# Will this change to a Trainium2 kernel pass its check?

The kernel runs 3 model parts in a row (pythia1b, helium, granmoe) on the 8 cores of one Trainium2 chip. It is written with Tile and Bass and kept as a source tree under src/, which a build step joins into one file. The check builds it, runs it in the instruction-level simulator with the race detector on, and compares the outputs with a reference. The source before the change passes.

## The change

~~~diff
--- a/src/helium/down.py
+++ b/src/helium/down.py
@@ -39,4 +39,5 @@
                 finish(k, s, e, nc.scalar, made.bank(e), made.out(e), done, aside)
     s.frees(done, *p.w_down, *p.hid)
     made.close()
+    return aside
 
--- a/src/pythia1b/plan.py
+++ b/src/pythia1b/plan.py
@@ -48,8 +48,8 @@
         self.y = [a("late", 6144 + 3072 * j, f"y{j}", [P, 8, HALF], BF, (0, 9)) for j in range(2)]
         self.own = [[a("small", 6144 + 768 * (1 - h) + 384 * j, f"own{h}{j}", shape, BF, (5, 11)) for j in range(2)] for h, shape in enumerate(([P, 2, Q], [P, HALF]))]
         self.seen = a("const", 1824, "seen", [1, 16], BF, (0, 1))
-        self.acc = [a("early", 29824, "acc0", [P, 4, HALF], F32, (10, 10)), a("early", 56320, "acc1", [P, 4, HALF], F32, (6, 6))]
-        self.first_rows = a("small", 384, "first_rows", [Q, 1, 256], BF, (10, 11))
+        self.acc = [a("early", 29824, "acc0", [P, 4, HALF], F32, (9, 10)), a("early", 56320, "acc1", [P, 4, HALF], F32, (6, 6))]
+        self.first_rows = a("small", 384, "first_rows", [Q, 1, 256], BF, (9, 11))
         self.rows = [a("mlp", 20480, "rows01", [Q, 8, 256], BF, (10, 11)), a("small", 8448, "rows1", [Q, 2, 1, 256], BF, (6, 11))]
         self.all_first_rows = k.nc.dram_tensor("all_first_rows", [Q, 8, 256], BF)
         self.late_rows = k.nc.dram_tensor("late_rows", [Q, 2, 8, 256], BF)
--- a/src/schedule.py
+++ b/src/schedule.py
@@ -108,29 +108,30 @@
         def odd_rows():
             gains.extend(helium_norm.gains(k, s, 1))
             totals.append(helium_norm.squares(k, s, 1, totals[0]))
-        between = {4: lambda _: early_tile(k, s, 0),
-                   5: lambda _: early_tile(k, s, 1),
-                   6: lambda _: early_tile(k, s, 2),
-                   7: lambda _: (odd_rows(), early_tile(k, s, 3)),
-                   9: lambda _: totals.append(helium_norm.root(k, s, totals[1])),
+        between = {4: lambda _: (early_tile(k, s, 0), early_tile(k, s, 1)),
+                   5: lambda _: early_tile(k, s, 2),
+                   6: lambda _: (early_tile(k, s, 3), early_tile(k, s, 4)),
+                   7: lambda _: (odd_rows(), early_tile(k, s, 5)),
+                   8: lambda _: early_tile(k, s, 6),
+                   9: lambda _: (totals.append(helium_norm.root(k, s, totals[1])), early_tile(k, s, 7)),
                    10: lambda _: rows.turn(k, s, p.own[LATE], (0, 1), p.rows[LATE], p.rows[LATE][:, :, 0]),
-                   11: lambda mark: (output.zeros(k, s, mark), early_tile(k, s, 4)),
-                   12: lambda _: early_tile(k, s, 5)}
+                   11: lambda mark: output.zeros(k, s, mark)}
         made = gate.products(k, s, gains, between)
         gate.finish(k, s, made, totals[2])
         nc.scalar.preload_act_table(ACT.Sqrt)
+    k.x.scatter_parts(p.recv[EARLY][0][:], p.part[EARLY][0][:])
     rows.send(k, p.late_rows, p.rows[LATE])
     with Section(k) as s:
-        down.early(k, s, 0, range(6, 8))
-    k.x.scatter_parts(p.recv[EARLY][0][:], p.part[EARLY][0][:])
-    with Section(k) as s:
         down.early(k, s, 1, range(4))
-        helium_down.grid(k, s)
+        fold.early_on_dve(k, s, 0)
+        wait(nc.sync, helium_down.grid(k, s))
+        rows.turn_half(k, s, p.own[EARLY][0], p.first_rows, nc.scalar)
     k.x.scatter_parts(k.he.recv24[:], k.he.part24[:])
+    rows.send_half(k, p.all_first_rows, p.first_rows)
+    rows.store(k, [ENG.SP], rows.both(nc.sync, [p.rows[LATE]], p.late_rows, k.outs[0][192:384, :]))
     with Section(k) as s:
         helium_down.tiles(k, s, (8, 10), (nc.scalar,))
         turned = keys.pairs(k, s, range(6))
-        fold.early_on_dve(k, s, 0)
         helium_down.tiles(k, s, (12, 14), (nc.scalar,))
         turned += keys.pairs(k, s, range(6, 12))
         helium_down.tiles(k, s, (9,))
@@ -156,7 +157,6 @@
     scalar = k.nc.scalar
     granmoe_project.seen(k)
     with Section(k) as s:
-        rows.turn_half(k, s, p.own[EARLY][0], p.first_rows, scalar)
         down.early(k, s, 1, (4,))
         h, squared = granmoe_norm.rows(k, s)
         wait(k.nc.sync, h)
@@ -167,9 +167,9 @@
         new, marks = granmoe_project.turn(k, s, there)
         folded = helium_fold.tile_on_dve(k, s, 0)
         down.early(k, s, 1, (7,))
-    rows.send_half(k, p.all_first_rows, p.first_rows)
     k.x.scatter_parts(p.recv[EARLY][1][:], p.part[EARLY][1][:])
-    rows.store(k, [ENG.SP], rows.both(k.nc.sync, [p.rows[LATE]], p.late_rows, out[0][192:384, :]))
+    rows.store(k, [ENG.SP], [(k.nc.sync, p.first_rows[:, 0], out[0][0:96, 0:256]),
+                            (k.nc.sync, p.all_first_rows[:, 1:8].rearrange("p r f -> p (r f)"), out[0][0:96, 256:])])
     with Section(k) as s:
         powers = granmoe_scores.emit(k, s, turned, *marks)
         rows.turn(k, s, he.own, (0,), he.rows[0], he.rows[0][:, :, 0], folded, engine=scalar)
@@ -188,8 +188,6 @@
         output.project(k, s, there)
     rows.send(k, he.all_rows[:, :, :, 128:256], he.rows[1])
     output.send(k)
-    rows.store(k, [ENG.SP], [(k.nc.sync, p.first_rows[:, 0], out[0][0:96, 0:256]),
-                            (k.nc.sync, p.all_first_rows[:, 1:8].rearrange("p r f -> p (r f)"), out[0][0:96, 256:])])
     with Section(k) as s:
         folded = fold.early(k, s, 1)
         warm.fill(k, s, 5)
~~~

## Review

The diff moves the folding, turning and sending of the first early rows in src/schedule.py ahead of the helium tiles. This look starts from that hunk: which sections, sends and waits surround the moved calls?

~~~text
$ cat -n src/schedule.py | sed -n '84,163p'
84	    p = k.py
85	    with Section(k) as s:
86	        first = up.product(k, s, EARLY, 0)
87	        fold.late(k, s, 0)
88	        up.finish(k, s, EARLY, 0, *first)
89	        up.tiles(k, s, EARLY, (1, 2, 3))
90	        fold.late(k, s, 1)
91	    for j in range(2):
92	        k.x.gather_tiles(p.y[j][:], p.own[LATE][j][:])
93	def helium(k):
94	    nc, p = k.nc, k.py
95	    with Section(k) as s:
96	        more = [(k, s, EARLY, f, *up.product(k, s, EARLY, f)) for f in range(4, 8)]
97	        done, gains = more[-1][-1], []
98	        for which, rest in ((range(0, 2), more[:3]), (range(2, 4), more[3:]), (range(4, 8), [])):
99	            gains += helium_norm.gains(k, s, 0, which)
100	            for one in rest:
101	                up.finish(*one)
102	        odd_weights(k, s, gains[0], done)
103	        nc.scalar.preload_act_table(ACT.Sqrt)
104	        wait(nc.scalar, done)
105	        totals = [helium_norm.squares(k, s, 0)]
106	        keys.pad(k, s)
107	        k.stream.run(s, granmoe_load.cache(k, "k", 6) + granmoe_load.projections(k) + granmoe_load.cache(k, "v", 6))
108	        def odd_rows():
109	            gains.extend(helium_norm.gains(k, s, 1))
110	            totals.append(helium_norm.squares(k, s, 1, totals[0]))
111	        between = {4: lambda _: early_tile(k, s, 0),
112	                   5: lambda _: early_tile(k, s, 1),
113	                   6: lambda _: early_tile(k, s, 2),
114	                   7: lambda _: (odd_rows(), early_tile(k, s, 3)),
115	                   9: lambda _: totals.append(helium_norm.root(k, s, totals[1])),
116	                   10: lambda _: rows.turn(k, s, p.own[LATE], (0, 1), p.rows[LATE], p.rows[LATE][:, :, 0]),
117	                   11: lambda mark: (output.zeros(k, s, mark), early_tile(k, s, 4)),
118	                   12: lambda _: early_tile(k, s, 5)}
119	        made = gate.products(k, s, gains, between)
120	        gate.finish(k, s, made, totals[2])
121	        nc.scalar.preload_act_table(ACT.Sqrt)
122	    rows.send(k, p.late_rows, p.rows[LATE])
123	    with Section(k) as s:
124	        down.early(k, s, 0, range(6, 8))
125	    k.x.scatter_parts(p.recv[EARLY][0][:], p.part[EARLY][0][:])
126	    with Section(k) as s:
127	        down.early(k, s, 1, range(4))
128	        helium_down.grid(k, s)
129	    k.x.scatter_parts(k.he.recv24[:], k.he.part24[:])
130	    with Section(k) as s:
131	        helium_down.tiles(k, s, (8, 10), (nc.scalar,))
132	        turned = keys.pairs(k, s, range(6))
133	        fold.early_on_dve(k, s, 0)
134	        helium_down.tiles(k, s, (12, 14), (nc.scalar,))
135	        turned += keys.pairs(k, s, range(6, 12))
136	        helium_down.tiles(k, s, (9,))
137	        helium_fold.last_rows(k, s)
138	    k.x.send(k.gr.y1[:], k.he.own24[:], repeat="R p t -> S p R t")
139	    k.x.scatter_parts(k.he.recv[0][:], k.he.part[0][:])
140	    with Section(k) as s:
141	        helium_down.tiles(k, s, range(11, 16, 2))
142	    k.x.scatter_parts(k.he.recv[1][:], k.he.part[1][:])
143	    return turned
144	def early_tile(k, s, j):
145	    wait(k.nc.tensor, k.mark["hid", EARLY, 7])
146	    down.early(k, s, 0, (j,))
147	def odd_weights(k, s, here, up_done):
148	    wait(k.nc.sync, here)
149	    marks = k.stream.run(s, helium_load.gate_up(k, 1))
150	    for half in range(2):
151	        k.mark["weights", 8 + 4 * half] = marks[2 * half:2 * half + 2]
152	    wait(k.nc.sync, up_done)
153	    k.stream.run(s, helium_load.down(k) + granmoe_load.output(k))
154	def granmoe(k, turned):
155	    p, he, out = k.py, k.he, k.outs
156	    scalar = k.nc.scalar
157	    granmoe_project.seen(k)
158	    with Section(k) as s:
159	        rows.turn_half(k, s, p.own[EARLY][0], p.first_rows, scalar)
160	        down.early(k, s, 1, (4,))
161	        h, squared = granmoe_norm.rows(k, s)
162	        wait(k.nc.sync, h)
163	        down.early(k, s, 1, (5,))
~~~

Lines 122 to 143 and 157 to 162 showed the surroundings: sections with scatter_parts and sends between them, first_rows formerly turned in granmoe. From the names in the hunk, what does rows.py order on, and on which queues and engines do turn_half, both and store run?

~~~text
$ cat -n src/common/rows.py | sed -n '1,75p'
1	from src.common import evacuate, transpose
2	from src.common.names import P
3	Q = 96
4	def turn_half(k, s, own, rows, engine, *marks):
5	    bank = k.banks.next(s)
6	    done = transpose.into(k, bank, [(bank.b[0:Q, P * j:P * (j + 1)], own[:, j]) for j in range(2)], P, *marks)
7	    s.frees(evacuate.copy(k, engine, bank, done, rows[:, 0], bank.b[0:Q, 0:2 * P]), rows)
8	    s.frees(done, own)
9	def send_half(k, dst, src):
10	    k.x.send_home([dst[:, :, :]], lambda r: [(dst[:, r], src[:, 0])])
11	def turn(k, s, own, which, rows, out, *marks, engine=None):
12	    nc, n = k.nc, len(which)
13	    bank = k.banks.next(s)
14	    pairs = [(bank.b[0:Q, P * (n * t + i):P * (n * t + i + 1)], own[j][:, Q * t:Q * (t + 1)]) for t in range(2) for i, j in enumerate(which)]
15	    done = transpose.into(k, bank, pairs, P, *marks)
16	    src = bank.b[0:Q, 0:2 * P * n].rearrange("p (t f) -> p t f", t=2)
17	    there = evacuate.copy(k, engine or nc.vector, bank, done, out, src)
18	    s.frees(done, *(own[j] for j in which))
19	    s.frees(there, rows)
20	def send(k, dst, src):
21	    k.x.send_home([dst[:, :, :, :]], lambda r: [(dst[:, t, r, :], src[:, t, 0, :]) for t in range(2)])
22	def store(k, engines, stores):
23	    for _ in k.x.at_home(*engines):
24	        for queue, rows, out in stores:
25	            if len(rows.shape) == 3 and len(out.shape) == 2:
26	                out = out.rearrange("(t p) n -> p t n", p=Q)
27	            queue.dma_start(out=out, in_=rows)
28	def both(queue, own, rows, out):
29	    n = own[0].shape[-1]
30	    mine = [(queue, t[:, :, 0], out[:, n * i:n * (i + 1)]) for i, t in enumerate(own)]
31	    return [*mine, (queue, rows[:, :, 1:8].rearrange("p t r f -> p t (r f)"), out[:, n * len(own):])]
~~~

The same hunk in src/schedule.py moves fold.early_on_dve and the plan file gives new intervals to acc0 and first_rows. This look opens src/pythia1b/plan.py: which tiles lie near acc0 and first_rows?

~~~text
$ cat -n src/pythia1b/plan.py | sed -n '1,75p'
1	from src.common.names import BF, F32, P
2	from src.pythia1b.config import FF_TILES, HALF, K, Q, ROWS
3	class Plan:
4	    def __init__(self, k):
5	        a = k.arena.place
6	        self.w_k = a("early", 0, "w_k", [P, K, 256], BF, (0, 2))
7	        self.w_q = a("early", 8192, "w_q", [P, K, 256], BF, (0, 2))
8	        self.w_v = a("early", 16384, "w_v", [P, K, 256], BF, (0, 2))
9	        self.x = [a("early", 24576 + 4096 * i, f"x{i}", [P, 2048], BF, (0, 1)) for i in range(3)]
10	        self.xt = a("early", 36864, "xt", [P, K, ROWS], BF, (1, 2))
11	        self.ha = a("early", 49152, "ha", [P, K, ROWS + 2], BF, (1, 2))
12	        self.hm = a("hm", 0, "hm", [P, K, ROWS + 2], BF, (1, 6))
13	        self.w_o = a("mlp", 0, "w_o", [P, 2, 2048], BF, (0, 10))
14	        self.w_up = [a("mlp", 8192 * (1 + i), f"w_up{i}", [P, 4, 1024], BF, (0, 6)) for i in range(4)]
15	        self.w_down = [a("mlp", 8192 * (5 + i), f"w_down{i}", [P, 2, 2048], BF, (0, 10)) for i in range(4)]
16	        self.stats = a("att", 14208, "stats", [P, 2, 4, 6], F32, (1, 2))
17	        self.sums = a("att", 14400, "sums", [P, 2], F32, (1, 2))
18	        self.junk = a("att", 5376, "junk", [P, 2048], BF, (1, 1))
19	        self.mv = a("att", 14496, "mv", [P, 2, 3], F32, (1, 2))
20	        self.var = a("att", 14528, "var", [P, 2, 2], F32, (1, 2))
21	        self.split = a("att", 14560, "split", [P, 2, 2, 3], BF, (1, 2))
22	        self.mean = a("part", 6144, "mean_bc", [P, ROWS], F32, (2, 8))
23	        self.root = a("part", 7680, "root_bc", [P, ROWS], F32, (2, 8))
24	        self.tmp = [a("part", 9216 + 1536 * i, f"tmp{i}", [P, ROWS], F32, (2, 2)) for i in range(2)]
25	        self.pre = [a("part", 9216 + 768 * i, f"pre{i}", [P, HALF], F32, (3, 8)) for i in range(4)]
26	        self.folded = a("const", 1632, "folded", [P, 14, 2], F32, (2, 6))
27	        self.up_bias = a("const", 1760, "up_bias", [P, FF_TILES, 2], F32, (2, 6))
28	        self.soft = a("const", 1536, "soft", [Q, 4, 4], F32, (3, 4))
29	        self.bias = a("const", 1600, "bias_od", [P, 2], F32, (0, 11))
30	        self.xc = a("att", 2304, "xc", [P, 3, 256], BF, (1, 6))
31	        self.angle_rows = a("att", 1536, "angle_rows", [Q, 2, P], BF, (0, 1))
32	        self.angles = a("part", 2048, "angles", [Q, 4, 4, 32], BF, (0, 2))
33	        self.xct = a("att", 0, "xct", [P, 2, ROWS], BF, (0, 11))
34	        self.cos = a("att", 3840, "cos", [64, ROWS], BF, (0, 2))
35	        self.sin = a("att", 4608, "sin", [64, ROWS], BF, (0, 2))
36	        self.k = a("att", 5376, "k", [P, 2, ROWS], BF, (2, 4))
37	        self.q = a("att", 6912, "q", [P, 2, ROWS], BF, (2, 4))
38	        self.v = a("att", 8448, "v", [P, 3, 256], BF, (2, 4))
39	        self.vt = a("part", 0, "vt", [P, 2, ROWS], BF, (2, 4))
40	        self.turn = a("att", 9984, "turn", [64, 2, ROWS], F32, (2, 2))
41	        self.p = [a("att", 9984 + 768 * i, f"p{i}", [Q, ROWS], BF, (3, 4)) for i in range(4)]
42	        self.pt = [a("att", 3840, "pt_early", [P, 2, HALF], BF, (4, 4)), a("att", 13056, "pt_late", [P, 3, HALF], BF, (4, 4))]
43	        self.mix = [a("att", 1536, "mix_early", [P, 2, HALF], BF, (4, 10)), a("att", 4608, "mix_late", [P, 2, HALF], BF, (4, 5))]
44	        self.hid = [[a("hid", 3072 * (1 - h) + 384 * f, f"hid{h}{f}", [P, HALF], BF, (4, 5) if h else (6, 10)) for f in range(FF_TILES)] for h in range(2)]
45	        self.part = [[a("part", at + 3072 * j, f"part{h}{j}", [P, 8, HALF], BF, life) for j in range(2)] for h, (at, life) in enumerate(((6144, (8.5, 11)), (0, (5, 6))))]
46	        self.recv = [None, [a("late", 3072 * j, f"recv1{j}", [P, 8, HALF], BF, (0, 6)) for j in range(2)]]
47	        self.recv[0] = [a(*at, f"recv0{j}", [P, 8, HALF], BF, life) for j, (at, life) in enumerate(((("att", 2304), (7, 11)), (("late", 6144), (10, 11))))]
48	        self.y = [a("late", 6144 + 3072 * j, f"y{j}", [P, 8, HALF], BF, (0, 9)) for j in range(2)]
49	        self.own = [[a("small", 6144 + 768 * (1 - h) + 384 * j, f"own{h}{j}", shape, BF, (5, 11)) for j in range(2)] for h, shape in enumerate(([P, 2, Q], [P, HALF]))]
50	        self.seen = a("const", 1824, "seen", [1, 16], BF, (0, 1))
51	        self.acc = [a("early", 29824, "acc0", [P, 4, HALF], F32, (10, 10)), a("early", 56320, "acc1", [P, 4, HALF], F32, (6, 6))]
52	        self.first_rows = a("small", 384, "first_rows", [Q, 1, 256], BF, (10, 11))
53	        self.rows = [a("mlp", 20480, "rows01", [Q, 8, 256], BF, (10, 11)), a("small", 8448, "rows1", [Q, 2, 1, 256], BF, (6, 11))]
54	        self.all_first_rows = k.nc.dram_tensor("all_first_rows", [Q, 8, 256], BF)
55	        self.late_rows = k.nc.dram_tensor("late_rows", [Q, 2, 8, 256], BF)
~~~

Plan lines 47 to 53 gave the intervals: recv00 lives 7 to 11, acc0 and first_rows formerly began at 10; what the numbers mean is not shown there. The diff calls fold.early_on_dve: what does it wait on, and how does it use acc0 and own?

~~~text
$ cat -n src/pythia1b/fold.py | sed -n '1,60p'
1	from src.common import evacuate, fold
2	from src.common.names import ALU
3	from src.common.order import wait
4	from src.pythia1b.config import EARLY, LATE, Q, columns
5	def sums_on_dve(k, acc, recv):
6	    wait(k.nc.vector, k.mark.get("acc"))
7	    done, m = fold.parts_on_dve(k, acc, recv)
8	    return done, k.dve.up(k.nc.vector.tensor_tensor(out=acc[:, 0, :], in0=acc[:, 0, :], in1=acc[:, 1, :], op=ALU.add), after=m)
9	def late(k, s, j):
10	    nc, p = k.nc, k.py
11	    recv, out, acc = p.recv[LATE][j], p.own[LATE][j], p.acc[LATE]
12	    done, m = sums_on_dve(k, acc, recv)
13	    there = k.dve.up(nc.vector.scalar_tensor_tensor(out=out[:], in0=acc[:, 0, :], scalar=p.bias[:, j:j + 1], in1=p.xct[:, j, columns(LATE)], op0=ALU.add, op1=ALU.add), after=m)
14	    k.mark["acc"] = there
15	    s.frees(done, recv)
16	    s.frees(there, out, acc, p.bias, p.xct)
17	def early_on_dve(k, s, t):
18	    nc, p = k.nc, k.py
19	    recv, out, acc = p.recv[EARLY][t], p.own[EARLY][t], p.acc[EARLY]
20	    done, m = sums_on_dve(k, acc, recv)
21	    for j in range(2):
22	        there = k.dve.up(nc.vector.scalar_tensor_tensor(out=out[:, j], in0=acc[:, 0, Q * j:Q * (j + 1)], scalar=p.bias[:, j:j + 1], in1=p.xct[:, j, Q * t:Q * (t + 1)], op0=ALU.add, op1=ALU.add), after=m)
23	    k.mark["acc"] = there
24	    s.frees(done, recv)
25	    s.frees(there, out, acc, p.bias, p.xct)
26	def early(k, s, t):
27	    p = k.py
28	    recv, out = p.recv[EARLY][t], p.own[EARLY][t]
29	    for j in range(2):
30	        bank, rows = k.banks.next(s), slice(Q * j, Q * (j + 1))
31	        done = fold.parts(k, bank, bank.f[:, 0:Q], [recv[:, r, rows] for r in range(8)])
32	        there = evacuate.add_tensor(k, bank, done, out[:, j], bank.f[:, 0:Q], p.xct[:, j, Q * t:Q * (t + 1)], p.bias[:, j:j + 1])
33	    s.frees(done, recv)
34	    s.frees(there, out, p.bias, p.xct)
35	    return there
~~~

Among the tiles sharing acc0's early region and first_rows' small region, this look asks which others are placed near bytes 29824 and 384, with their intervals, across src. The plan lines read before covered the pythia1b placements.

~~~text
$ grep -rnE '"(early|small)"' src
src/common/arena.py:6:    "small": 12064,
src/common/arena.py:8:    "early": 61504,
src/pythia1b/plan.py:6:        self.w_k = a("early", 0, "w_k", [P, K, 256], BF, (0, 2))
src/pythia1b/plan.py:7:        self.w_q = a("early", 8192, "w_q", [P, K, 256], BF, (0, 2))
src/pythia1b/plan.py:8:        self.w_v = a("early", 16384, "w_v", [P, K, 256], BF, (0, 2))
src/pythia1b/plan.py:9:        self.x = [a("early", 24576 + 4096 * i, f"x{i}", [P, 2048], BF, (0, 1)) for i in range(3)]
src/pythia1b/plan.py:10:        self.xt = a("early", 36864, "xt", [P, K, ROWS], BF, (1, 2))
src/pythia1b/plan.py:11:        self.ha = a("early", 49152, "ha", [P, K, ROWS + 2], BF, (1, 2))
src/pythia1b/plan.py:49:        self.own = [[a("small", 6144 + 768 * (1 - h) + 384 * j, f"own{h}{j}", shape, BF, (5, 11)) for j in range(2)] for h, shape in enumerate(([P, 2, Q], [P, HALF]))]
src/pythia1b/plan.py:51:        self.acc = [a("early", 29824, "acc0", [P, 4, HALF], F32, (10, 10)), a("early", 56320, "acc1", [P, 4, HALF], F32, (6, 6))]
src/pythia1b/plan.py:52:        self.first_rows = a("small", 384, "first_rows", [Q, 1, 256], BF, (10, 11))
src/pythia1b/plan.py:53:        self.rows = [a("mlp", 20480, "rows01", [Q, 8, 256], BF, (10, 11)), a("small", 8448, "rows1", [Q, 2, 1, 256], BF, (6, 11))]
src/granmoe/plan.py:9:        self.sel = a("small", 9472, "g_sel", [P, 2, P], BF, (0, 6))
src/granmoe/plan.py:10:        self.swp = a("small", 9984, "g_swp", [P, 2, P], BF, (0, 6))
src/granmoe/plan.py:16:        self.kt = a("early", 0, "g_kt", [P, PAIRS, KEYS], BF, (9, 10))
src/granmoe/plan.py:17:        self.y1 = a("small", 0, "g_y1", [P, K, ROWS], BF, (0, 11))
src/granmoe/plan.py:18:        self.sq = a("early", 14720, "g_sq", [P, K, ROWS], BF, (10, 10))
src/granmoe/plan.py:19:        self.h = a("early", 15104, "g_h", [P, K, ROWS], BF, (10, 10))
src/granmoe/plan.py:20:        self.root = a("early", 15488, "g_root", [P, ROWS], F32, (10, 10))
src/granmoe/plan.py:21:        self.qkv = a("early", 15584, "g_qkv", [P, 2, ROWS], BF, (10, 10))
src/granmoe/plan.py:22:        self.qb = a("early", 15680, "g_qb", [P, PAIRS * 52], BF, (8.5, 10))
src/granmoe/plan.py:23:        self.vn = a("early", 21152, "g_vn", [ROWS, P], BF, (8.5, 10))
src/granmoe/plan.py:24:        self.p = a("early", 21440, "g_p", [48, KEYS], BF, (10, 10))
src/granmoe/plan.py:25:        self.fresh = a("early", 17728, "g_fresh", [ROWS, 48], BF, (10, 10))
src/granmoe/plan.py:26:        self.pt = a("early", 20672, "g_pt", [P, RUN, 48], BF, (8.5, 10))
src/granmoe/plan.py:27:        self.mix = a("early", 18016, "g_mix", [P, 2, ROWS], BF, (10, 10))
src/granmoe/plan.py:28:        self.y2 = a("early", 18112, "g_y2", [P, K, ROWS], BF, (11, 11))
src/granmoe/plan.py:29:        self.rows = a("early", 18496, "g_rows", [ROWS, 1024], BF, (11, 11))
src/granmoe/plan.py:30:        self.soft = a("early", 20544, "g_soft", [48, 4], F32, (10, 10))
src/granmoe/plan.py:31:        self.diagonal = a("early", 20576, "g_diagonal", [48, 48], BF, (10, 10))
src/granmoe/plan.py:32:        self.recv = a("small", 3072, "g_recv", [P, 8, 192], BF, (0, 11))
src/helium/plan.py:6:        self.w_gate = [a("early", 28160 * j, f"w_gate{j}", [P, 8, UNITS], BF, (3, 8)) for j in range(2)]
src/helium/plan.py:7:        self.w_up = [a("early", 28160 * j + 14080, f"h_w_up{j}", [P, 8, UNITS], BF, (3, 8)) for j in range(2)]
src/helium/plan.py:10:        self.g = [a("early", 56320 + 768 * i, f"g{i}", [P, ROWS], F32, (8, 8)) for i in range(2)]
src/helium/plan.py:11:        self.u = [a("early", 57856 + 768 * i, f"u{i}", [P, ROWS], F32, (8, 8)) for i in range(2)]
src/helium/plan.py:12:        self.root = a("early", 59392, "root", [P, ROWS], F32, (8, 8))
src/helium/plan.py:14:        self.acc = [a("small", at, f"h_acc{i}", [P, 2, ROWS], F32, (8, 8)) for i, at in enumerate((9472, 1408))]
src/helium/plan.py:15:        self.sums = a("small", 11008, "h_sums", [P, ROWS], BF, (8, 8))
src/helium/plan.py:22:        self.recv24 = a("small", 11392, "h_recv24", [P, 8, n], BF, (0, 11))
src/helium/plan.py:24:        self.own = [a("small", 7680 + 384 * j, f"h_own{j}", [P, ROWS], BF, (10, 11)) for j in range(2)]
~~~

The diff now waits on the return value of helium_down.grid. In src/helium/down.py, what is aside, who increments it, and what do grid and tiles put on each engine?

~~~text
$ cat -n src/helium/down.py | sed -n '1,45p'
1	from src.common import evacuate, matmul
2	from src.common.names import ALU, P
3	from src.common.order import wait
4	from src.helium.config import FF, LAST, ROWS
5	ONE_BY_ONE = 3
6	def operands(k, d):
7	    p = k.he
8	    return [(p.w_down[f // 2][0:n, f % 2, d * P:(d + 1) * P], p.hid[f][0:n]) for f, n in enumerate(FF)]
9	def last_rows(k, s, d, src, done):
10	    p, row = k.he, k.py.y[d % 2]
11	    wait(k.nc.vector, done)
12	    there = k.dve.up(k.nc.vector.scalar_tensor_tensor(out=p.part24[:, d, :], in0=row[:, d // 2, LAST], scalar=0.125, in1=src[:, LAST], op0=ALU.mult, op1=ALU.add))
13	    s.frees(there, p.part24, row)
14	    return there
15	def finish(k, s, d, engine, bank, src, *marks):
16	    part = k.he.part[d % 2]
17	    s.frees(evacuate.copy(k, engine, bank, list(marks), part[:, d // 2, :], src), part)
18	def tiles(k, s, which, engines=None):
19	    p, engines = k.he, engines or (k.nc.vector, k.nc.scalar)
20	    for i, d in enumerate(which):
21	        bank = k.banks.next(s)
22	        done = matmul.group(k, bank, bank.f[:, 0:ROWS], operands(k, d))
23	        finish(k, s, d, engines[i % len(engines)], bank, bank.f[:, 0:ROWS], done)
24	    s.frees(done, *p.w_down, *p.hid)
25	    return done
26	def grid(k, s):
27	    p, nc, made = k.he, k.nc, matmul.Grid(k, s, 8, ROWS)
28	    pairs, n, left = [operands(k, d) for d in range(8)], len(FF), []
29	    for c in range(n - ONE_BY_ONE):
30	        for d, both in enumerate(pairs):
31	            made.add(d, *both[c])
32	    for d, both in enumerate(pairs):
33	        for c in range(n - ONE_BY_ONE, n):
34	            inst = made.add(d, *both[c], c == n - 1)
35	        if d % 2:
36	            done = k.pe.up(inst)
37	            aside = [last_rows(k, s, e, made.out(e), done) for e in (d - 1, d)][1]
38	            for e in (d - 1, d):
39	                finish(k, s, e, nc.scalar, made.bank(e), made.out(e), done, aside)
40	    s.frees(done, *p.w_down, *p.hid)
41	    made.close()
~~~

down.py lines 11 and 36 to 41 showed grid waiting the vector queue on done inside last_rows and returning nothing; the diff returns aside, the up of the last rows of the final pair. Early and small placements showed w_gate1 ending at interval 8. The diff uses wait from src.common.order: how do wait and the order code behave?

~~~text
$ cat -n src/common/order.py | sed -n '1,75p'
1	class Count:
2	    def __init__(self, tc, name):
3	        self.name, self.sem = name, tc.alloc_semaphore(name)
4	        self.n = 0
5	        self.entry = 0
6	        self.seen = {}
7	    def up(self, inst, after=None, by=1):
8	        if after is not None and after[1] > after[0].entry:
9	            inst.wait_op(after[0].sem, after[1] - after[0].entry, "sem-ge")
10	        inst.then_inc(self.sem, by)
11	        self.n += by
12	        return self, self.n
13	def flat(marks):
14	    for mark in marks:
15	        if isinstance(mark, list):
16	            yield from flat(mark)
17	        elif mark is not None:
18	            yield mark
19	def wait(engine, *marks):
20	    for mark in flat(marks):
21	        count, value = mark
22	        if value > count.entry and value > count.seen.get(engine, 0):
23	            engine.wait_ge(count.sem, value - count.entry)
24	            count.seen[engine] = value
25	class Section:
26	    def __init__(self, k):
27	        self.k, self.done, self.last, self.constants = k, {}, {}, {}
28	    def __enter__(self):
29	        for count in self.k.counts:
30	            count.entry = count.n
31	            count.seen = {}
32	        self.guard = self.k.tc.tile_critical(done=self.done)
33	        self.guard.__enter__()
34	        self.banks = {}
35	        self.k.section = self
36	        return self
37	    def frees(self, mark, *tensors):
38	        count, value = mark
39	        assert value > count.entry, "a mark from before this section"
40	        for t in tensors:
41	            before = self.last.get((t.name, count.name))
42	            self.last[t.name, count.name] = (count, max(value, before[1] if before else 0), t)
43	    def __exit__(self, *exc):
44	        if exc[0] is None:
45	            for bank in self.banks.values():
46	                for mark in flat([bank.free]):
47	                    if mark[1] > mark[0].entry:
48	                        self.frees(mark, bank.tensor)
49	            for count, value, t in self.last.values():
50	                self.done.setdefault((count.sem, value - count.entry), []).append(t[:])
51	            for count in self.k.counts:
52	                if count.n > count.entry:
53	                    self.done.setdefault((count.sem, count.n - count.entry), [])
54	            if self.done:
55	                self.done[next(iter(self.done))].extend(t[:] for t in self.constants.values())
56	            self.k.section = None
57	        return self.guard.__exit__(*exc)
~~~

The moved scatter_parts, send_home and at_home calls belong to k.x. This look asks where these and the Section class, frees and the arena's place are defined.

~~~text
$ grep -rnE 'def (scatter_parts|send_home|at_home|send|gather_tiles|frees|place|up|close|parts_on_dve|copy|into|next)\b|class ' src
src/common/evacuate.py:3:def copy(k, engine, bank, ready, out, in_):
src/common/transpose.py:2:def into(k, bank, pairs, rows, *marks):
src/common/arena.py:15:class Arena:
src/common/arena.py:26:    def close(self):
src/common/arena.py:28:    def place(self, region, at, name, shape, dtype, phases):
src/common/banks.py:2:class Bank:
src/common/banks.py:8:class Banks:
src/common/banks.py:11:    def next(self, section):
src/common/stream.py:3:class Stream:
src/common/order.py:1:class Count:
src/common/order.py:7:    def up(self, inst, after=None, by=1):
src/common/order.py:25:class Section:
src/common/order.py:37:    def frees(self, mark, *tensors):
src/common/setup.py:5:def place(k):
src/common/rows.py:20:def send(k, dst, src):
src/common/vectors.py:6:class Vectors:
src/common/fold.py:5:def parts_on_dve(k, acc, recv):
src/common/matmul.py:10:class Grid:
src/common/matmul.py:27:    def close(self):
src/common/exchange.py:6:class Exchange:
src/common/exchange.py:12:    def close(self):
src/common/exchange.py:14:    def send(self, dst, src, **pattern):
src/common/exchange.py:19:    def scatter_parts(self, dst, src):
src/common/exchange.py:21:    def gather_tiles(self, dst, src):
src/common/exchange.py:23:    def send_home(self, whole, pairs):
src/common/exchange.py:36:    def at_home(self, *engines):
src/common/kernel.py:6:class Kernel:
src/pythia1b/plan.py:3:class Plan:
src/pythia1b/up.py:12:class Late:
src/granmoe/output.py:21:def send(k):
src/granmoe/plan.py:3:class Plan:
src/build.py:43:class Module:
src/build.py:112:            self.edit(n.lineno, line.index(n.name.encode(), line.index(b"class " if isinstance(n, ast.ClassDef) else b"def ", n.col_offset) + 4), n.name, self.prefix + n.name)
src/build.py:181:    def place(name):
src/helium/plan.py:3:class Plan:
~~~

order.py lines 19 to 33 showed that wait only adds what its marks name and that a section is one critical region. The grep pointed to transpose.py line 2, called by rows.turn_half without marks in the section that now also folds. Which engine transposes, and what does it wait on with no marks?

~~~text
$ cat -n src/common/transpose.py | sed -n '1,40p'
1	from src.common.order import wait
2	def into(k, bank, pairs, rows, *marks):
3	    nc = k.nc
4	    wait(nc.tensor, bank.free, *marks)
5	    for out, in_ in pairs:
6	        inst = nc.tensor.transpose(out, in_, k.use(k.ident)[0:rows, 0:rows])
7	    return k.pe.up(inst)
~~~

The fold and turn_half share a section in the changed schedule. The grep pointed to banks.py lines 2 to 11. How many banks are there, in what order are they given out, and what must the tensor engine await for a new one?

~~~text
$ cat -n src/common/banks.py | sed -n '1,40p'
1	from src.common.names import BF, F32, P
2	class Bank:
3	    def __init__(self, nc, i):
4	        self.tensor = nc.alloc_psum_tensor(f"bank{i}", [P, 512], F32)
5	        self.f = self.tensor[:]
6	        self.b = self.tensor[:].bitcast(BF)
7	        self.free = None
8	class Banks:
9	    def __init__(self, nc):
10	        self.ring = [Bank(nc, i) for i in range(8)]
11	    def next(self, section):
12	        bank = self.ring.pop(0)
13	        self.ring.append(bank)
14	        section.banks[bank.tensor.name] = bank
15	        return bank
16	    def hold(self, section, n):
17	        held = [self.next(section) for _ in range(n)]
18	        self.ring = [bank for bank in self.ring if bank not in held]
19	        return held
20	    def release(self, held):
21	        self.ring = self.ring + held
~~~

The grid from down.py precedes turn_half in the changed section, and the grep pointed to matmul.py lines 10 to 27 for Grid. Which banks does it take, and when does each become free for the transpose?

~~~text
$ cat -n src/common/matmul.py | sed -n '1,45p'
1	from src.common.names import P
2	from src.common.order import wait
3	def group(k, bank, out, pairs, *marks):
4	    nc = k.nc
5	    wait(nc.tensor, bank.free, *marks)
6	    last = len(pairs) - 1
7	    for i, (left, right) in enumerate(pairs):
8	        inst = nc.tensor.matmul(out, lhsT=left, rhs=right, start=i == 0, stop=i == last)
9	    return k.pe.up(inst)
10	class Grid:
11	    def __init__(self, k, s, count, cols, per=2):
12	        self.k, self.count, self.cols, self.per = k, count, cols, per
13	        self.banks = k.banks.hold(s, -(-count // per))
14	        self.empty = list(self.banks)
15	    def bank(self, i):
16	        return self.banks[i // self.per]
17	    def out(self, i, n=P):
18	        at = self.cols * (i % self.per)
19	        return self.bank(i).f[0:n, at:at + self.cols]
20	    def add(self, i, left, right, last=False):
21	        bank, nc = self.bank(i), self.k.nc
22	        start = bank in self.empty
23	        if start:
24	            self.empty.remove(bank)
25	            wait(nc.tensor, bank.free)
26	        return nc.tensor.matmul(self.out(i, left.shape[-1]), lhsT=left, rhs=right, start=start, stop=last, skip_group_check=True)
27	    def close(self):
28	        self.k.banks.release(self.banks)
~~~

transpose.py line 4 and banks.py lines 11 to 15 showed the tensor engine awaiting bank.free and marks only; matmul.py line 13 holds four banks, released behind the four others. Open hazards: own[EARLY][0] read without a mark of the fold, part00 bank use in gate, interval 9 memory. Where is bank.free set?

~~~text
$ grep -rnE '\.free\b|hold\(|release\(|def early|evacuate\.copy|banks\.next|down\.early' src
src/schedule.py:124:        down.early(k, s, 0, range(6, 8))
src/schedule.py:127:        down.early(k, s, 1, range(4))
src/schedule.py:144:def early_tile(k, s, j):
src/schedule.py:146:    down.early(k, s, 0, (j,))
src/schedule.py:160:        down.early(k, s, 1, (4,))
src/schedule.py:163:        down.early(k, s, 1, (5,))
src/schedule.py:166:        down.early(k, s, 1, (6,))
src/schedule.py:169:        down.early(k, s, 1, (7,))
src/common/evacuate.py:6:        bank.free = k.act.up(engine.copy(out=out, in_=in_))
src/common/evacuate.py:8:        bank.free = k.dve.up(engine.tensor_copy(out=out, in_=in_))
src/common/evacuate.py:9:    return bank.free
src/common/evacuate.py:17:    bank.free = k.dve.up(inst)
src/common/evacuate.py:18:    return bank.free
src/common/transpose.py:4:    wait(nc.tensor, bank.free, *marks)
src/common/warm.py:4:    bank = k.banks.next(s)
src/common/warm.py:6:    wait(k.nc.tensor, bank.free)
src/common/warm.py:9:    bank.free = k.pe.up(inst)
src/common/banks.py:7:        self.free = None
src/common/banks.py:16:    def hold(self, section, n):
src/common/banks.py:20:    def release(self, held):
src/common/order.py:46:                for mark in flat([bank.free]):
src/common/setup.py:13:def early(k):
src/common/rows.py:5:    bank = k.banks.next(s)
src/common/rows.py:7:    s.frees(evacuate.copy(k, engine, bank, done, rows[:, 0], bank.b[0:Q, 0:2 * P]), rows)
src/common/rows.py:13:    bank = k.banks.next(s)
src/common/rows.py:17:    there = evacuate.copy(k, engine or nc.vector, bank, done, out, src)
src/common/rms.py:12:    bank.free = k.act.up(nc.scalar.activation(out=out, in_=sums, func=ACT.Sqrt, bias=eps, scale=1.0 / features))
src/common/rms.py:14:    wait(nc.vector, bank.free)
src/common/vectors.py:25:        bank = k.banks.next(s)
src/common/vectors.py:33:        there = evacuate.copy(k, k.nc.vector, bank, done, out, in_)
src/common/matmul.py:5:    wait(nc.tensor, bank.free, *marks)
src/common/matmul.py:13:        self.banks = k.banks.hold(s, -(-count // per))
src/common/matmul.py:25:            wait(nc.tensor, bank.free)
src/common/matmul.py:28:        self.k.banks.release(self.banks)
src/common/softmax.py:12:    bank.free = k.act.up(nc.scalar.activation(out=out, in_=scores, func=ACT.Exp, bias=stat[:, 0:1], scale=scale, accum_out=stat[:, 1:2]))
src/common/softmax.py:13:    return bank.free
src/pythia1b/down.py:17:        bank = k.banks.next(s)
src/pythia1b/down.py:19:        there = evacuate.copy(k, nc.scalar, bank, done, p.part[half][d % 2][:, d // 2, :], bank.f[:, 0:HALF])
src/pythia1b/down.py:23:def early(k, s, t, which):
src/pythia1b/down.py:26:        bank = k.banks.next(s)
(114 lines in all)
~~~

The grep showed bank.free set in evacuate.py, warm.py, rms.py and softmax.py, and src/pythia1b/down.py line 26 takes a bank in early, but not the engine that evacuates it. The own[EARLY][0] hazard remains open towards firing, since no printed line orders the transpose after the fold. Gate banks, scatter queues and send order were not opened. Does the check report that race?

## Verdict

1. The change puts fold.early_on_dve(0), the grid and rows.turn_half into one Section. Before, the fold (schedule.py line 133) and turn_half (line 159) stood in different sections, so the boundary and s.frees(there, out) in fold.py line 25 ordered them.
2. Between the instructions of one section only explicit marks order engines (order.py lines 19-33). fold.py lines 21-22 write own[EARLY][0] on the vector engine and return no mark; rows.py line 6 passes none to transpose.into, and transpose.py line 4 has the tensor engine wait only for bank.free.
3. The new wait on grid's aside (after the fold in vector order) is placed on nc.sync, not on nc.tensor. It orders no transpose.
4. Could bank.free carry the order? The grid holds four banks (matmul.py line 13) and close puts them behind the other four (banks.py line 21). turn_half takes the ring's front, a bank not evacuated after aside. The grid's tensor waits (matmul.py line 25) likely concern evacuations earlier than the fold. So the read of own is unordered with its write.
5. Memory: acc0, 29824 to 32896, starts at interval 9; w_gate1 ends at 8, and g_kt, from byte 0, already shared interval 10 with acc0. first_rows at 384 has h_acc1 at 1408, ending at 8. No new overlap was seen.
6. Open: banks used by the early tiles in gate, part00 lifetime from 8.5, and scatter and send queue order, not read. Step 4 weighs most: likely a data race.

Forecast: data race.

## The check

~~~text
tile_stack_pythia1b_helium_granmoe.py: 49 modules, 1693 lines
E   concourse.bass_interp.WorkerRaceCondition: Worker process crashed during simulation: 1 (exit code 1), 2 (exit code 1), 3 (exit code 1), 4 (exit code 1), 5 (exit code 1), 6 (exit code 1), 7 (exit code 1), 8 (exit code 1)
E   Worker 1 raised bass_rust.RaceCondition: Single-core race (core 0)
E   WRITE(timed_kernel/own00_184) without proper synchronization with prior op READ(timed_kernel/own00_184) which is PE instruction #1204, but this WRITE is only synchronized with PE instructions through #1067.
E   Prior Instruction I-2548 :  PE Matmult wait:S[act]>=79 out=[dt.bfloat16@bank4_set:[[1024, 96], [1, 128]]] in=[dt.bfloat16@timed_kernel/ident_94_set:[[128, 128], [1, 128]], dt.bfloat16@timed_kernel/own00_184_set:[[192, 128], [1, 96]]] start_tensor_calc=True stop_tensor_calc=True is_transpose=True tile_size=(128, 128) tile_position=(0, 0)  layer=timed_kernel
E   Current Instruction I-2460 : DVE TensorScalarPtr wait:S[dve]>=194 out=[dt.bfloat16@timed_kernel/own00_184_set:[[192, 128], [1, 96]]] in=[dt.float32@timed_kernel/acc0_189_set:[[768, 128], [1, 96]], dt.float32@timed_kernel/bias_od_138_set:[[2, 128], [1, 1]], dt.bfloat16@timed_kernel/xct_142_set:[[768, 128], [1, 96]]] op0=AluOpType.add reverse0=False op1=AluOpType.add reverse1=False apply_transpose=False is_tensor_scalar_addr=False is_scalar_tensor_tensor=True is_tensor_tensor_scan=False negate_second_output=False  update:S[dve]++1 layer=timed_kernel
E   Prior READ AP: PhysicalAccessPattern(ap=[[192, 128], [1, 96]], offset=0, dtype=dt.bfloat16, dynamic_ap_info=None, memref='timed_kernel/own00_184', memsetref='timed_kernel/own00_184_set', shape_register=None, bass_ap=None)
E   Current WRITE AP: PhysicalAccessPattern(ap=[[192, 128], [1, 96]], offset=0, dtype=dt.bfloat16, dynamic_ap_info=None, memref='timed_kernel/own00_184', memsetref='timed_kernel/own00_184_set', shape_register=None, bass_ap=None)
E   Shadow view of prior READ:1434
E   Shadow view of current WRITE:1434
E   Prior Instruction Traceback:
E     File "test_sim_stack_pythia1b_helium_granmoe.py", line 1161, in test_tile_stack_pythia1b_helium_granmoe
E       _rtest()
E     File "test_sim_stack_pythia1b_helium_granmoe.py", line 867, in test_tile_stack_pythia1b_helium_granmoe
E       _ret = tile_stack_pythia1b_helium_granmoe_kernel(tc, ins, outs)
E     File "src/main.py:15, in tile_stack_pythia1b_helium_granmoe_kernel
E       schedule__run(tc, ins, outs)
E     File "src/schedule.py:27, in schedule__run
E       schedule__granmoe(k, schedule__helium(k))
E     File "src/schedule.py:128, in schedule__helium
E       common_rows__turn_half(k, s, p.own[pythia1b_config__EARLY][0], p.first_rows, nc.scalar)
E     File "src/common/rows.py:6, in common_rows__turn_half
E       done = common_transpose__into(k, bank, [(bank.b[0:common_rows__Q, common_names__P * j:common_names__P * (j + 1)], own[:, j]) for j in range(2)], common_names__P, *marks)
E     File "src/common/transpose.py:6, in common_transpose__into
E       inst = nc.tensor.transpose(out, in_, k.use(k.ident)[0:rows, 0:rows])
E   Current Instruction Traceback:
E     File "test_sim_stack_pythia1b_helium_granmoe.py", line 1161, in test_tile_stack_pythia1b_helium_granmoe
E       _rtest()
E     File "test_sim_stack_pythia1b_helium_granmoe.py", line 867, in test_tile_stack_pythia1b_helium_granmoe
E       _ret = tile_stack_pythia1b_helium_granmoe_kernel(tc, ins, outs)
E     File "src/main.py:15, in tile_stack_pythia1b_helium_granmoe_kernel
E       schedule__run(tc, ins, outs)
E     File "src/schedule.py:27, in schedule__run
E       schedule__granmoe(k, schedule__helium(k))
E     File "src/schedule.py:126, in schedule__helium
E       pythia1b_fold__early_on_dve(k, s, 0)
E     File "src/pythia1b/fold.py:22, in pythia1b_fold__early_on_dve
E       there = k.dve.up(nc.vector.scalar_tensor_tensor(out=out[:, j], in0=acc[:, 0, pythia1b_config__Q * j:pythia1b_config__Q * (j + 1)], scalar=p.bias[:, j:j + 1], in1=p.xct[:, j, pythia1b_config__Q * t:pythia1b_config__Q * (t + 1)], op0=common_names__ALU.add, op1=common_names__ALU.add), after=m)
E   caused by RuntimeError: in instruction I-2460: OpDebugInfo(OpDebugInfoData { op_name: None, tensorizer_id: None, filename: Some("tile_stack_pythia1b_helium_granmoe.py"), lineno: Some(1087), bass_funcname: Some("pythia1b_fold__early_on_dve"), kernel_name: Some("test_tile_stack_pythia1b_helium_granmoe:timed_kernel"), 
E   (The other workers' errors are in this exception's `raised`, and on stderr.)
1 failed
~~~

## Finding the cause

The check answered yes: RaceCondition on core 0, own00_184 written by I-2460 of fold.py line 22, read by the tensor transpose I-2548 of transpose.py line 6. The transpose waited only on the act semaphore, at least 79. Does handing the mark of the fold to turn_half remove this race, and does another appear?

The message names own00_184: the tensor transpose I-2548 (rows.py line 6, transpose.py line 6) reads it, and the vector operation I-2460 (fold.py line 22) writes it. The transpose carries only the bank.free wait, S[act]>=79, and the simulator reached the read before the write. The change placed fold.early_on_dve and rows.turn_half in one Section at schedule.py lines 126 and 128; they stood in separate sections before. Inside a section, order.py lines 19 to 24 wait only for marks handed over, early_on_dve returns none, and turn_half receives none. The wait on grid's mark at line 127 is on nc.sync, so it does not hold the tensor engine. The mark of the last fold operation must reach the transpose.

~~~diff
--- a/src/pythia1b/fold.py
+++ b/src/pythia1b/fold.py
@@ -23,6 +23,7 @@
     k.mark["acc"] = there
     s.frees(done, recv)
     s.frees(there, out, acc, p.bias, p.xct)
+    return there
 def early(k, s, t):
     p = k.py
     recv, out = p.recv[EARLY][t], p.own[EARLY][t]
--- a/src/schedule.py
+++ b/src/schedule.py
@@ -123,9 +123,9 @@
     rows.send(k, p.late_rows, p.rows[LATE])
     with Section(k) as s:
         down.early(k, s, 1, range(4))
-        fold.early_on_dve(k, s, 0)
+        folded = fold.early_on_dve(k, s, 0)
         wait(nc.sync, helium_down.grid(k, s))
-        rows.turn_half(k, s, p.own[EARLY][0], p.first_rows, nc.scalar)
+        rows.turn_half(k, s, p.own[EARLY][0], p.first_rows, nc.scalar, folded)
     k.x.scatter_parts(k.he.recv24[:], k.he.part24[:])
     rows.send_half(k, p.all_first_rows, p.first_rows)
     rows.store(k, [ENG.SP], rows.both(nc.sync, [p.rows[LATE]], p.late_rows, k.outs[0][192:384, :]))
~~~

The tensor engine awaits the vector count of the last fold operation before both transposes, so the race on own00 should vanish. The fold precedes grid's vector work and needs nothing from the transposes, so no cycle is seen. The kernel likely passes, with gate banks and send order not read.

~~~text
tile_stack_pythia1b_helium_granmoe.py: 49 modules, 1694 lines
Relative error of output 0 in the simulator: 3.685e-03
Relative error of output 1 in the simulator: 4.500e-03
Relative error of output 2 in the simulator: 4.597e-03
1 passed
~~~

The fix was run again with one part left out at a time (lines of the changed kernel):
- src/pythia1b/fold.py:26: needed; without it: E   concourse.bass_interp.WorkerRaceCondition: Worker process crashed during simulation: 2 (exit code 1), 4 (exit code 1), 7 (exit code 1)
- src/schedule.py:126: needed; without it: E   NameError: name 'folded' is not defined
- src/schedule.py:128: needed; without it: E   concourse.bass_interp.WorkerRaceCondition: Worker process crashed during simulation: 1 (exit code 1), 2 (exit code 1), 5 (exit code 1), 6 (exit code 1), 7 (exit code 1)

## Why

The change put fold.early_on_dve and rows.turn_half into one Section of src/schedule.py; before, they stood in separate sections. The vector engine writes own00 in src/pythia1b/fold.py line 22, and the tensor engine reads it in src/common/transpose.py line 6. The transpose waited on S[act]>=79, and no mark of the fold reached it; the new wait on grid's mark is on nc.sync. The check raised RaceCondition on own00_184. With the fold's mark returned and handed to turn_half the check passed; with the return or the argument left out, it ended in WorkerRaceCondition. To carry away: in these runs the transpose of own00 held with the fold in an earlier section, or in the same section with its mark handed over, and failed in the same section without that mark.

Read before the verdict: src/schedule.py:84-163, src/common/rows.py:1-75, src/pythia1b/plan.py:1-75, src/pythia1b/fold.py:1-60, src/helium/down.py:1-45, src/common/order.py:1-75, src/common/transpose.py:1-40, src/common/banks.py:1-40, src/common/matmul.py:1-45.
